# Will this change to a Trainium2 kernel pass its check?

The kernel runs 3 model parts in a row (vith, stable3, phimoe) on the 8 cores of one Trainium2 chip. It is written with Tile and Bass and kept as a source tree under src/, which a build step joins into one file. The check builds it, runs it in the instruction-level simulator with the race detector on, and compares the outputs with a reference. The source before the change passes.

## The change

~~~diff
--- a/src/schedule.py
+++ b/src/schedule.py
@@ -48,7 +48,8 @@
     for g in c.GROUPS:
         ln2.open_exchanges(env, g)
         ln2.clear(env, g)
-    attn.run(env, fold.Bias(env, (attend.MIX, *attend.WEIGHTS)).steps())
+    bias = fold.Bias(env, (attend.MIX, 0, 1)).steps()
+    attn.run(env, bias[0:5])
     for g in c.GROUPS:
         oproj.begin(env, g)
     for n in range(3):
@@ -61,7 +62,9 @@
     oproj.piece(env, c.R, 1)
     oproj.piece(env, c.R, 2)
     h2 = ln2.normalize(env, c.R)
-    warm.pe(env, 20, 0)
+    for step in bias[5:]:
+        step()
+    warm.pe(env, 10, 2)
     up.run(env, c.Z, [lambda: ln2.turned(env, c.R, h2), lambda: ln2.keep(env, c.R)], fold.weight_steps(env),
            lambda last: env.stream.start(moe_load.up(env, 0), after=last))
     lm_hand.open_exchanges(env)
~~~

## Review

The diff alters src/schedule.py near lines 48 to 66: it splits the steps of fold.Bias and shortens warm.pe. Which files in src/ define or call fold, Bias, weight_steps and warm.pe, and where is schedule.py importing them from?

~~~text
$ grep -rnE 'Bias\(|weight_steps|def pe\(|warm\.pe|import .*(fold|warm|attend)|WEIGHTS|MIX\b' src
src/stable3/config.py:7:MIX = ((0, 128), (128, 128), (256, 64))
src/stable3/layer.py:2:from src.common import attend, mm
src/stable3/attn.py:1:from src.common import attend, mm, turn
src/stable3/attn.py:35:        ps = env.bank(attend.WEIGHTS[j % 2], [128, PAIR, 256], name="s_rt3")
src/stable3/attn.py:58:        for n, (at, width) in enumerate(c.MIX):
src/stable3/fold.py:29:def weight_steps(env):
src/schedule.py:3:from src.common import attend, consts, warm
src/schedule.py:9:from src.stable3 import fold, hand as lm_hand, layer, load as lm_load, oproj as lm_oproj, plan as lm_plan, reduce as lm_reduce
src/schedule.py:37:    warm.pe(env, 22, 7)
src/schedule.py:51:    attn.run(env, fold.Bias(env, (attend.MIX, *attend.WEIGHTS)).steps())
src/schedule.py:64:    warm.pe(env, 20, 0)
src/schedule.py:65:    up.run(env, c.Z, [lambda: ln2.turned(env, c.R, h2), lambda: ln2.keep(env, c.R)], fold.weight_steps(env),
src/schedule.py:76:    warm.pe(env, 8, 3)
src/schedule.py:79:    warm.pe(env, 8, 6)
src/schedule.py:92:    warm.pe(env, 10, 2)
src/schedule.py:103:    warm.pe(env, 20, 0)
src/common/warm.py:7:def pe(env, n, bank):
src/common/attend.py:8:SCORES, WEIGHTS, ROWS, MIX = (0, 2), (4, 5), 6, 7
src/vith/attn.py:2:from src.common import attend, mm, turn
src/vith/attn.py:34:        ps = env.bank(attend.WEIGHTS[j % 2], [128, n, self.g.tokens], name="s_rt")
src/vith/attn.py:44:        ps = env.bank((attend.MIX, attend.SCORES[0])[n % 2], [128, c.HEADS, c.HD + 1], name="mix")
~~~

The result showed that src/schedule.py line 51 builds fold.Bias on banks MIX 7 and WEIGHTS 4, 5, that the change makes them 7, 0, 1, and that src/stable3/fold.py line 29 defines weight_steps. What do the Bias steps read, write and allocate, how many steps are there, and on which banks?

~~~text
$ cat -n src/stable3/fold.py | sed -n '1,65p'
1	from concourse import mybir
2	from src.common import mm
3	from src.common.env import F32
4	from src.stable3 import config as c
5	OP = mybir.AluOpType
6	ACT = mybir.ActivationFunctionType
7	STRIP = 32
8	def columns(env):
9	    b = env.b_cols = env.place("stable3.b_cols")
10	    env.nc.gpsimd.memset(b[:], 0.0)
11	    at = env.consts.first_column("stable3_b_a")
12	    env.nc.gpsimd.tensor_copy(b[:, :, 0], env.consts.columns[:, at:at + 2 * c.KT])
13	class Bias:
14	    def __init__(self, env, banks):
15	        self.env, self.banks = env, banks
16	        self.rows = env.bias3 = env.place("stable3.bias")
17	    def steps(self):
18	        return [lambda n=n, m=m: self._step(n, m) for n in range(3) for m in range(5)]
19	    def _step(self, n, m):
20	        env = self.env
21	        if m == 0:
22	            self.ps = env.bank(self.banks[n], [128, c.WIDTH], F32, "bias3")
23	        for x in range(4):
24	            k = 5 * x + m
25	            w = (env.w_lo, env.w_hi)[k // c.KT][:, n, k % c.KT, :]
26	            env.nc.tensor.matmul(self.ps[x * STRIP:(x + 1) * STRIP, :], env.b_cols[:, k, :], w, start=m == 0, stop=m == 4)
27	        if m == 4:
28	            mm.copy(env, "act", self.rows[:, n * c.WIDTH:(n + 1) * c.WIDTH], self.ps[:])
29	def weight_steps(env):
30	    return [lambda k=k: _weight(env, k) for k in range(c.KT)]
31	def _weight(env, k):
32	    lo, hi, gain = env.w_lo[:, :, k, :], env.w_hi[:, :, k, :], env.consts.column
33	    env.nc.scalar.activation(lo, lo, ACT.Copy, scale=gain("stable3_g_a", k))
34	    env.nc.vector.scalar_tensor_tensor(lo, hi, gain("stable3_g_a", c.KT + k), lo, op0=OP.mult, op1=OP.add)
~~~

fold.py lines 18 to 28 showed 15 steps: three banks of five steps, each closing with an act copy into stable3.bias; steps 5 to 14 use banks 0 and 1 after the change. What surrounds the two hunks in src/schedule.py, and what runs before and after line 64?

~~~text
$ cat -n src/schedule.py | sed -n '20,99p'
20	    print("arena peak", env.arena.peak)
21	    env.stream, env.rank0, env.moves = Stream(env), Rank0(env), {}
22	    env.x1, env.x1_parts, env.h2T_all, env.hidT, env.got, env.y0, env.got_mix, env.got3, env.w_in = {}, {}, {}, {}, {}, {}, {}, {}, {}
23	    with tc.manual_schedule(engines={PE, ACT, DVE, POOL}):
24	        begin(env)
25	        vith(env)
26	        stable3(env)
27	        phimoe(env)
28	def begin(env):
29	    env.consts = k = Consts(env)
30	    warm.begin(env)
31	    env.stream.start([k.columns_load(0)] + load.first(env) + [k.columns_load(1)] + lm_load.qkv(env) + load.rest(env) + lm_load.rest(env)
32	                     + moe_load.gates(env))
33	    load.own_rows(env)
34	    env.qkT = env.place("vith.qkT")
35	    attend.pad(env, env.qkT, 2)
36	    k.make_columns(0)
37	    warm.pe(env, 22, 7)
38	    front.begin(env)
39	def constants(env):
40	    env.consts.rest()
41	    env.consts.make_columns(1)
42	    fold.columns(env)
43	    for g in c.GROUPS:
44	        attn.open_exchange(env, g)
45	    route.constants(env)
46	def vith(env):
47	    front.run(env, constants)
48	    for g in c.GROUPS:
49	        ln2.open_exchanges(env, g)
50	        ln2.clear(env, g)
51	    attn.run(env, fold.Bias(env, (attend.MIX, *attend.WEIGHTS)).steps())
52	    for g in c.GROUPS:
53	        oproj.begin(env, g)
54	    for n in range(3):
55	        oproj.piece(env, c.Z, n)
56	    h2 = ln2.normalize(env, c.Z)
57	    oproj.piece(env, c.R, 0)
58	    ln2.turned(env, c.Z, h2)
59	    down.open_exchanges(env, c.Z)
60	    ln2.keep(env, c.Z)
61	    oproj.piece(env, c.R, 1)
62	    oproj.piece(env, c.R, 2)
63	    h2 = ln2.normalize(env, c.R)
64	    warm.pe(env, 20, 0)
65	    up.run(env, c.Z, [lambda: ln2.turned(env, c.R, h2), lambda: ln2.keep(env, c.R)], fold.weight_steps(env),
66	           lambda last: env.stream.start(moe_load.up(env, 0), after=last))
67	    lm_hand.open_exchanges(env)
68	    down.open_exchanges(env, c.R)
69	    layer.begin(env)
70	    sums = reduce.Reduce(env, c.Z, (0, 1, 2))
71	    down.run(env, c.Z, [lambda m=m: sums.begin(m) for m in range(3)])
72	    up.run(env, c.R)
73	    moe.prepare(env)
74	    for m in range(3):
75	        sums.finish(m)
76	    warm.pe(env, 8, 3)
77	    lm_hand.run(env, env.y0[c.Z][0:c.Z.own, :], (6, 7))
78	    down.run(env, c.R)
79	    warm.pe(env, 8, 6)
80	def stable3(env):
81	    moe.load_flag(env)
82	    for half in range(2):
83	        lm_oproj.open_exchanges(env, half)
84	    moe_hand.open_exchange(env)
85	    moe.open_exchanges(env)
86	    lm_reduce.begin(env)
87	    env.rank0.publish(env.outs[0], env.y0[c.Z][0:c.Z.own, :], 2, 4)
88	    last = layer.first_half(env, reduce.Reduce(env, c.R, (6, 7, 6)).all)
89	    env.stream.start(moe_load.up(env, 1), after=last)
90	    env.rank0.store()
91	    layer.second_half(env)
92	    warm.pe(env, 10, 2)
93	    lm_reduce.run(env, env.y0[c.Z], 0, (0, 1, 2, 3))
94	    parts = [layer.second_oproj(env, 0)]
95	    moe_hand.run(env)
96	    parts.append(layer.second_oproj(env, 1))
97	    for side, part in enumerate(parts):
98	        lm_oproj.send(env, 1, side, part)
99	    env.rank0.publish(env.outs[0], env.y0[c.R][0:c.R.own, :], 0, 2)
~~~

schedule.py lines 46 to 66 showed that steps 5 to 14 move behind oproj.piece and ln2.normalize, so stable3.b_cols, placed by fold.py line 9, is read later. Where are the lifetimes of stable3.b_cols and stable3.bias declared, and which lines hold the arena's plan and its clock?

~~~text
$ grep -rnE 'b_cols|bias3|stable3\.bias|"bias"|arena|def place|def bank|clock' src
src/stable3/plan.py:1:from src.common.arena import Buf
src/stable3/plan.py:7:    Buf("stable3.b_cols", (P, 2 * c.KT, 32), BF16, "start", "vith.qkv"),
src/stable3/plan.py:8:    Buf("stable3.bias", (P, 3 * c.WIDTH), BF16, "start", "stable3.first"),
src/stable3/fold.py:9:    b = env.b_cols = env.place("stable3.b_cols")
src/stable3/fold.py:16:        self.rows = env.bias3 = env.place("stable3.bias")
src/stable3/fold.py:22:            self.ps = env.bank(self.banks[n], [128, c.WIDTH], F32, "bias3")
src/stable3/fold.py:26:            env.nc.tensor.matmul(self.ps[x * STRIP:(x + 1) * STRIP, :], env.b_cols[:, k, :], w, start=m == 0, stop=m == 4)
src/stable3/qkv.py:13:            env.nc.tensor.matmul(ps[n][:], env.consts.strips[:], env.bias3[:, n * c.WIDTH:(n + 1) * c.WIDTH], start=True, stop=False)
src/schedule.py:4:from src.common.arena import Arena
src/schedule.py:16:    sbuf = stack.enter_context(tc.tile_pool(name="arena", bufs=1))
src/schedule.py:19:    env.arena = Arena(sbuf, psum, bufs, SBUF_BYTES)
src/schedule.py:20:    print("arena peak", env.arena.peak)
src/common/rank0.py:15:        env.arena.count += 1
src/common/rank0.py:16:        whole = env.nc.dram_tensor(f"rows_{env.arena.count}", [CORES * rows, width], BF16)
src/common/rank0.py:18:        with env.tc.collective(replica_groups=GROUPS, shared_outs=[whole[:, :]], sems=1, stream=f"rank0.{env.arena.count}") as cc:
src/common/warm.py:1:from src.common.arena import Buf
src/common/arena.py:4:from src.common import clock
src/common/arena.py:23:        return clock.at(self.first), clock.at(self.last)
src/common/arena.py:54:    def place(self, name, copy=0):
src/common/arena.py:60:    def bank(self, first, shape, dtype, name="ps"):
src/common/consts.py:2:from src.common.arena import Buf
src/common/env.py:14:    arena: object = None
src/common/env.py:20:    def place(self, name, copy=0):
src/common/env.py:21:        return self.arena.place(name, copy)
src/common/env.py:22:    def bank(self, first, shape, dtype=F32, name="ps"):
src/common/env.py:23:        return self.arena.bank(first, shape, dtype, name)
src/vith/plan.py:1:from src.common.arena import Buf
src/phimoe/plan.py:2:from src.common.arena import Buf
src/build.py:3:The modules import each other as usual, by full path: "from src.common.arena import place", "from src.common import arena".
src/build.py:181:    def place(name):
~~~

src/stable3/plan.py line 7 declares stable3.b_cols from start to vith.qkv and line 8 stable3.bias to stable3.first; the arena lies in src/common/arena.py. How does the arena place buffers whose lifetimes are disjoint?

~~~text
$ cat -n src/common/arena.py | sed -n '1,75p'
1	import random
2	from dataclasses import dataclass
3	from concourse import mybir
4	from src.common import clock
5	BANK = 2048
6	GRAIN = 64
7	@dataclass(frozen=True)
8	class Buf:
9	    name: str
10	    shape: tuple
11	    dtype: object
12	    first: str
13	    last: str
14	    copies: int = 1
15	    @property
16	    def bytes(self):
17	        n = mybir.dt.size(self.dtype)
18	        for d in self.shape[1:]:
19	            n *= d
20	        return -(-n // GRAIN) * GRAIN
21	    @property
22	    def life(self):
23	        return clock.at(self.first), clock.at(self.last)
24	def _fit(bufs):
25	    placed, offsets = [], {}
26	    for b in bufs:
27	        size, (lo, hi) = b.bytes * b.copies, b.life
28	        assert lo <= hi, f"{b.name}: lives backwards"
29	        at = 0
30	        for o, n in sorted((o, n) for o, n, (s, e) in placed if s <= hi and lo <= e):
31	            if at + size <= o:
32	                break
33	            at = max(at, o + n)
34	        placed.append((at, size, (lo, hi)))
35	        offsets[b.name] = at
36	    return offsets, max(o + n for o, n, _ in placed)
37	def solve(bufs, limit):
38	    rng = random.Random(1)
39	    by_size = sorted(bufs, key=lambda b: (-b.bytes * b.copies, b.name))
40	    best = _fit(by_size)
41	    for _ in range(400):
42	        if best[1] <= limit:
43	            break
44	        best = min(best, _fit(sorted(by_size, key=lambda b: -b.bytes * b.copies * rng.uniform(0.5, 2))), key=lambda f: f[1])
45	    assert best[1] <= limit, f"the buffers need {best[1]} bytes of {limit}"
46	    return best
47	class Arena:
48	    def __init__(self, sbuf, psum, bufs, limit):
49	        self.sbuf, self.psum = sbuf, psum
50	        self.bufs = {b.name: b for b in bufs}
51	        assert len(self.bufs) == len(bufs), "two buffers of one name"
52	        self.offsets, self.peak = solve(bufs, limit)
53	        self.count = 0
54	    def place(self, name, copy=0):
55	        b = self.bufs[name]
56	        assert 0 <= copy < b.copies
57	        self.count += 1
58	        label = f"{name.replace('.', '_')}_{self.count}"
59	        return self.sbuf.tile(list(b.shape), b.dtype, name=label, tag=label, offset=self.offsets[name] + copy * b.bytes)
60	    def bank(self, first, shape, dtype, name="ps"):
61	        self.count += 1
62	        label = f"{name}_{self.count}"
63	        return self.psum.tile(list(shape), dtype, name=label, tag=label, offset=first * BANK)
~~~

src/stable3/plan.py line 7 gives stable3.b_cols the lifetime start to vith.qkv, and arena.py lines 4 and 23 ask the clock. What names does the clock hold in order, and which buffers in src/ are declared with which first and last times?

~~~text
$ grep -rnE 'Buf\(|^ORDER|^TIMES|"vith\.qkv"|"start"' src
src/stable3/plan.py:5:    Buf("stable3.w_lo", (P, 3, c.KT, c.WIDTH), BF16, "start", "stable3.first"),
src/stable3/plan.py:6:    Buf("stable3.w_hi", (P, 3, c.KT, c.WIDTH), BF16, "start", "vith.down.z"),
src/stable3/plan.py:7:    Buf("stable3.b_cols", (P, 2 * c.KT, 32), BF16, "start", "vith.qkv"),
src/stable3/plan.py:8:    Buf("stable3.bias", (P, 3 * c.WIDTH), BF16, "start", "stable3.first"),
src/stable3/plan.py:9:    Buf("stable3.w_o", (P, 3, c.DIM), BF16, "start", "phimoe.hand"),
src/stable3/plan.py:10:    Buf("stable3.trig", (P, 2, c.TILES, c.ROPE), BF16, "start", "stable3.first"),
src/stable3/plan.py:11:    Buf("stable3.zn", (c.OWN, c.HALF), BF16, "stable3.hand", "stable3.hand"),
src/stable3/plan.py:12:    Buf("stable3.zT", (P, c.KT // 2, c.OWN), BF16, "stable3.hand", "stable3.hand", 2),
src/stable3/plan.py:13:    Buf("stable3.zT_all", (P, 8, c.KT // 2, c.OWN), BF16, "vith.up.z", "stable3.qkv", 2),
src/stable3/plan.py:14:    Buf("stable3.hT", (P, c.KT, P), BF16, "stable3.hand", "stable3.first", c.TILES),
src/stable3/plan.py:15:    Buf("stable3.qk", (P, 2 * c.HEADS, c.HD), BF16, "stable3.qkv", "stable3.first", 4),
src/stable3/plan.py:16:    Buf("stable3.turned", (P, 4, 2 * c.HEADS, c.ROPE), BF16, "stable3.qkv", "stable3.first", 2),
src/stable3/plan.py:17:    Buf("stable3.v", (P, c.TILES, c.HEADS, c.HD + 1), BF16, "vith.down.z", "stable3.attn"),
src/stable3/plan.py:18:    Buf("stable3.qkT", (P, 2 * c.HEADS, c.TOKENS), BF16, "vith.down.z", "stable3.attn"),
src/stable3/plan.py:19:    Buf("stable3.pT", (P, c.HEADS, c.PT[-1]), BF16, "stable3.first", "stable3.attn"),
src/stable3/plan.py:20:    Buf("stable3.mix", (P, c.WIDTH), BF16, "stable3.first", "stable3.attn", 2),
src/stable3/plan.py:21:    Buf("stable3.mixT", (P, 3, c.TOKENS), BF16, "vith.down.z", "phimoe.hand"),
src/stable3/plan.py:22:    Buf("stable3.part.0", (P, 2, c.DIM // 2), BF16, "stable3.first", "phimoe.hand", 2),
src/stable3/plan.py:23:    Buf("stable3.got.0", (P, 2, c.DIM // 2), BF16, "vith.up.r", "phimoe.hand", 2),
src/stable3/plan.py:24:    Buf("stable3.part.1", (P, 2, c.DIM // 2), BF16, "stable3.attn", "stable3.reduce", 2),
src/stable3/plan.py:25:    Buf("stable3.got.1", (P, 2, c.DIM // 2), BF16, "stable3.first", "stable3.reduce", 2),
src/stable3/plan.py:26:    Buf("stable3.y1.0", (P, c.DIM), BF16, "stable3.first", "phimoe.reduce"),
src/stable3/plan.py:27:    Buf("stable3.y1.1", (P, c.DIM), BF16, "stable3.reduce", "phimoe.reduce"),
src/common/clock.py:2:    "start",
src/common/clock.py:3:    "vith.qkv", "vith.attn.z", "vith.attn.r",
src/common/warm.py:3:BUFFERS = (Buf("warm", (P, 512), BF16, "start", "end"),)
src/common/consts.py:14:    Buf("ident", (P, P), BF16, "start", "end"),
src/common/consts.py:15:    Buf("neg_ident", (P, P), BF16, "start", "stable3.attn"),
src/common/consts.py:16:    Buf("ones", (1, P), BF16, "start", "end"),
src/common/consts.py:17:    Buf("neg_half", (P, 1), F32, "start", "end"),
src/common/consts.py:18:    Buf("sel", (P, 2 * SEL + 16), BF16, "start", "end"),
src/common/consts.py:19:    Buf("mask_tr", (P, P), BF16, "start", "stable3.attn"),
src/common/consts.py:20:    Buf("mask_rt", (P, P), BF16, "start", "stable3.attn"),
src/common/consts.py:21:    Buf("raw", (P, WIDTH), BF16, "start", "vith.attn.z", 2),
src/common/consts.py:22:    Buf("columns", (P, WIDTH), F32, "start", "end"),
src/common/consts.py:23:    Buf("strips", (P, P), BF16, "start", "stable3.first"),
src/vith/plan.py:5:    Buf("vith.x", (P, c.DIM), BF16, "start", "vith.qkv", 6),
src/vith/plan.py:6:    Buf("vith.xn", (P, c.DIM), BF16, "vith.qkv", "vith.qkv", 4),
src/vith/plan.py:7:    Buf("vith.hT", (P, c.KT, c.TOKENS), BF16, "vith.qkv", "vith.qkv"),
src/vith/plan.py:8:    Buf("vith.w_qkv", (P, 3, c.KT, 160), BF16, "start", "vith.qkv"),
(88 lines in all)
~~~

arena.py lines 30 to 34 let buffers with disjoint lifetimes share bytes, and clock.py lines 2 and 3 put vith.attn.z after vith.qkv, where stable3.b_cols ends. The output stopped at src/vith/plan.py line 8. Which vith buffers there begin after vith.qkv and could lie on stable3.b_cols, and how large are they?

~~~text
$ cat -n src/vith/plan.py | sed -n '1,45p'
1	from src.common.arena import Buf
2	from src.common.env import BF16, P
3	from src.vith import config as c
4	ONCE = (
5	    Buf("vith.x", (P, c.DIM), BF16, "start", "vith.qkv", 6),
6	    Buf("vith.xn", (P, c.DIM), BF16, "vith.qkv", "vith.qkv", 4),
7	    Buf("vith.hT", (P, c.KT, c.TOKENS), BF16, "vith.qkv", "vith.qkv"),
8	    Buf("vith.w_qkv", (P, 3, c.KT, 160), BF16, "start", "vith.qkv"),
9	    Buf("vith.b_qkv", (1, c.QKV), BF16, "start", "vith.qkv"),
10	    Buf("vith.qk", (P, 320), BF16, "vith.qkv", "vith.qkv", 3),
11	    Buf("vith.v", (P, c.TILES, c.HEADS, c.HD + 1), BF16, "vith.qkv", "vith.attn.r"),
12	    Buf("vith.qkT", (P, 4, c.TOKENS), BF16, "start", "vith.attn.r"),
13	    Buf("vith.mix", (P, 160), BF16, "vith.attn.z", "vith.attn.r", 3),
14	    Buf("vith.w_oA", (P, 8, c.DIM), BF16, "start", "vith.oproj.r"),
15	    Buf("vith.w_oB", (P, 2, c.DIM), BF16, "start", "vith.oproj.r"),
16	    Buf("vith.b_o", (1, c.DIM), BF16, "start", "vith.oproj.r"),
17	    Buf("vith.b_down", (64, c.DIM), BF16, "start", "vith.up.z"),
18	    Buf("vith.w_up", (P, c.KT, c.FF), BF16, "start", "vith.up.r"),
19	    Buf("vith.w_down", (P, c.FT, c.DIM), BF16, "start", "vith.down.r"),
20	)
21	def _group(g):
22	    def at(stage):
23	        return "stable3.qkv" if (stage, g) == ("reduce", c.R) else f"vith.{stage}.{g.name}"
24	    last = "stable3.reduce" if g is c.Z else "phimoe.hand"
25	    turned = at("ln2") if g is c.Z else "vith.up.z"
26	    return (
27	        Buf(g.buf("pT"), (P, c.HEADS, c.TILES, g.tokens), BF16, "vith.attn.z", at("attn")),
28	        Buf(g.buf("mixA"), (P, 8, g.own), BF16, at("attn"), at("oproj")),
29	        Buf(g.buf("mixB"), (32, 8, g.own), BF16, at("attn"), at("oproj")),
30	        Buf(g.buf("gotA"), (P, 8, g.own), BF16, "start", at("oproj")),
31	        Buf(g.buf("gotB"), (P, 2, g.own), BF16, "start", at("oproj")),
32	        Buf(g.buf("x_own"), (g.own, c.DIM), BF16, "start", at("oproj")),
33	        Buf(g.buf("x1_hi"), (P, c.DIM), BF16, "vith.attn.z", at("reduce")),
34	        Buf(g.buf("x1_lo"), (P, c.DIM), BF16, "vith.attn.z", at("reduce")),
35	        Buf(g.buf("h2"), (g.own, c.DIM), BF16, at("ln2"), turned),
36	        Buf(g.buf("h2T"), (P, c.KT // 2, g.own), BF16, at("ln2"), turned, 2),
37	        Buf(g.buf("h2T_all"), (P, 8, c.KT // 2, g.own), BF16, "vith.attn.z", at("up"), 2),
38	        Buf(g.buf("hidT"), (P, c.FT, g.tokens), BF16, at("up"), at("down")),
39	        Buf(g.buf("part"), (P, g.tiles, 512), BF16, at("down"), at("reduce"), 3),
40	        Buf(g.buf("got"), (P, g.tiles, 512), BF16, "vith.ln2.z", at("reduce"), 3),
41	        Buf(g.buf("y0"), (P, c.DIM), BF16, "vith.ln2.r", last),
42	    )
43	BUFFERS = ONCE + _group(c.Z) + _group(c.R)
~~~

vith/plan.py lines 13, 27 to 29 and 33 to 42 declare buffers that begin at vith.attn.z or later and may be fitted over stable3.b_cols, which is now read after ln2. That is the first hazard; banks 0 and 1 are the second. What does the library do when a tile is allocated at an offset over a tile that is read later?

~~~text
$ grep -rnE 'overlap|released tile|after release|use.after|stale|evict' docs
(library or docs, not printed)
~~~

The grep pointed to docs/trainium-docs/programming-models/02-tile.md line 48: tiles with offsets may overlap and the first write of a later tile waits for the last use of the tiles written before it on the bytes they share. What do lines 44 to 52 say of a read of the old tile that comes after that first write?

~~~text
$ cat -n docs/trainium-docs/programming-models/02-tile.md | sed -n '44,52p'
(library or docs, not printed)
~~~

02-tile.md line 48 has a later tile's first write wait for the last use of an earlier-written tile on the same bytes and says nothing of an overwritten old tile, so a late read of stable3.b_cols can put a cycle behind an early write. From arena.py lines 16 to 46: which stages, dimensions, limit and phimoe buffers decide the bytes of stable3.b_cols?

~~~text
$ grep -rnE '^    "[a-z]|^(DIM|KT|TOKENS|OWN|TILES|FF|FT|HEADS|HD|WIDTH|HALF|QKV|ROPE|PT|Z|R|Z, R|SBUF_BYTES|SEL)\b.* = |= Group\(|Buf\("phimoe|    Buf\("moe|bufs = ' src
src/stable3/config.py:1:TOKENS, DIM, HALF = 512, 2560, 1280
src/stable3/config.py:2:TILES, KT = 4, HALF // 128
src/stable3/config.py:3:HEADS, HD, ROPE = 4, 80, 10
src/stable3/config.py:4:WIDTH = HEADS * HD
src/stable3/config.py:6:OWN = 64
src/stable3/config.py:8:PT = (0, 512, 896, 1152, 1280)
src/schedule.py:12:SBUF_BYTES = 205 * 1024
src/schedule.py:15:    bufs = consts.BUFFERS + warm.BUFFERS + plan.BUFFERS + lm_plan.BUFFERS + moe_plan.BUFFERS
src/common/clock.py:2:    "start",
src/common/clock.py:3:    "vith.qkv", "vith.attn.z", "vith.attn.r",
src/common/clock.py:4:    "vith.oproj.z", "vith.ln2.z", "vith.oproj.r", "vith.ln2.r",
src/common/clock.py:5:    "vith.up.z", "vith.down.z", "vith.up.r", "vith.reduce.z", "stable3.hand", "vith.down.r",
src/common/clock.py:6:    "stable3.qkv", "stable3.first", "stable3.attn", "phimoe.hand",
src/common/clock.py:7:    "phimoe.up", "stable3.reduce", "phimoe.down", "phimoe.reduce",
src/common/clock.py:8:    "end",
src/common/arena.py:50:        self.bufs = {b.name: b for b in bufs}
src/common/consts.py:11:WIDTH = sum(n for _, n in COLUMNS)
src/common/consts.py:12:SEL, EARLY = 48, 2
src/vith/config.py:2:TOKENS, DIM = 768, 1280
src/vith/config.py:3:TILES, KT = TOKENS // 128, DIM // 128
src/vith/config.py:4:HEADS, HD = 2, 80
src/vith/config.py:5:QKV = 3 * HEADS * HD
src/vith/config.py:6:FF, FT = 640, 5
src/vith/config.py:24:Z, R = Group("z", 2, 4), Group("r", 0, 2)
src/phimoe/config.py:1:TOKENS, DIM, KT = 256, 2048, 16
src/phimoe/config.py:5:OWN = 32
src/phimoe/config.py:6:FT = 7
src/phimoe/config.py:8:HALF = DIM // HALVES
src/phimoe/plan.py:7:    Buf("phimoe.w_in.0", (P, c.KT, 2 * c.FF), BF16, "vith.up.z", "phimoe.up"),
src/phimoe/plan.py:8:    Buf("phimoe.w_in.1", (P, c.KT, 2 * c.FF), BF16, "stable3.first", "phimoe.up"),
src/phimoe/plan.py:9:    Buf("phimoe.w_down", (P, 4, c.DIM // 4), BF16, "phimoe.hand", "phimoe.down", 4 * c.EXPERTS),
src/phimoe/plan.py:10:    Buf("phimoe.gates", (P, 2, c.EXPERTS), BF16, "start", "phimoe.down"),
src/phimoe/plan.py:11:    Buf("phimoe.route", (P, 6, 2, c.EXPERTS), F32, "vith.up.z", "phimoe.down"),
src/phimoe/plan.py:12:    Buf("phimoe.upper", (P, P), BF16, "start", "vith.down.z"),
src/phimoe/plan.py:13:    Buf("phimoe.all_ones", (P, P), BF16, "start", "vith.down.z"),
src/phimoe/plan.py:14:    Buf("phimoe.iota", (P, c.CHUNK), F32, "start", "phimoe.down"),
src/phimoe/plan.py:15:    Buf("phimoe.sel", (P, 2, SLOTS), BF16, "vith.up.z", "phimoe.down", 2),
src/phimoe/plan.py:16:    Buf("phimoe.spread", (P, 2, SLOTS), BF16, "vith.up.z", "phimoe.down"),
src/phimoe/plan.py:17:    Buf("phimoe.back", (SLOTS, 2, P), BF16, "vith.up.z", "phimoe.down", 2),
src/phimoe/plan.py:18:    Buf("phimoe.flag", (1, 1), mybir.dt.int32, "vith.up.z", "phimoe.down"),
(50 lines in all)
~~~

clock.py lines 2 to 8 put eight stages before vith.up.z, and the limit is 205 * 1024 bytes; phimoe FF and some sizes were not shown, so the bytes of stable3.b_cols stay open. From vith/plan.py lines 27 to 42 and schedule.py lines 46 to 66: where are the vith tiles placed, and which banks does each stage take?

~~~text
$ grep -rnE 'env\.place\(|def (run|clear|open_exchange|normalize|turned|keep|piece|begin)|env\.bank\(|step|memset' src/vith
src/vith/down.py:5:def open_exchanges(env, g):
src/vith/down.py:6:    env.got[g] = [env.place(g.buf("got"), m) for m in range(3)]
src/vith/down.py:9:def run(env, g, between=()):
src/vith/down.py:11:        part = env.place(g.buf("part"), m)
src/vith/down.py:13:            ps = env.bank(BANKS[(g.tiles * m + n) % 3], [128, width], name="down")
src/vith/reduce.py:6:        y0 = env.y0[g] = env.place(g.buf("y0"))
src/vith/reduce.py:8:            env.nc.gpsimd.memset(y0[c.Z.own:, :], 0.0)
src/vith/reduce.py:9:    def begin(self, m):
src/vith/reduce.py:11:        ps, cols = env.bank(self.banks[m], [g.own, width], name="y0"), slice(at, at + width)
src/vith/config.py:26:def cuts(width=DIM, step=512):
src/vith/config.py:27:    return [(c, min(step, width - c)) for c in range(0, width, step)]
src/vith/ln2.py:5:def normalize(env, g):
src/vith/ln2.py:7:    h2 = env.place(g.buf("h2"))
src/vith/ln2.py:16:def open_exchanges(env, g):
src/vith/ln2.py:17:    env.h2T_all[g] = [env.place(g.buf("h2T_all"), x) for x in range(2)]
src/vith/ln2.py:20:def turned(env, g, h2):
src/vith/ln2.py:23:        h2T = env.place(g.buf("h2T"), x)
src/vith/ln2.py:24:        ps = [env.bank(bank, [128, n, g.own], BF16, "h2T") for bank in (6 if g is c.Z else 2, 7)]
src/vith/ln2.py:31:def keep(env, g):
src/vith/ln2.py:39:def clear(env, g):
src/vith/ln2.py:40:    env.x1_parts[g] = env.place(g.buf("x1_hi")), env.place(g.buf("x1_lo"))
src/vith/ln2.py:44:                env.nc.gpsimd.memset(part[row:row * 2, :], 0.0)
src/vith/front.py:11:    def normalize(self):
src/vith/front.py:13:        self.xn = env.place("vith.xn", self.i % 4)
src/vith/front.py:22:        ps = [env.bank(TURN[first // 4 + odd], [128, len(ks) // 2, 256], BF16, "hT") for odd in range(2)]
src/vith/front.py:30:    nc, ps = env.nc, env.bank(QKV[i % 2], [128, c.QKV], name="qkv")
src/vith/front.py:34:    qk = env.place("vith.qk", i % 3)
src/vith/front.py:40:    pt = env.bank(HEADS[i % 2], [c.HD, 4, 128], BF16, "qkT")
src/vith/front.py:44:def begin(env):
src/vith/front.py:45:    env.hT, env.v = env.place("vith.hT"), env.place("vith.v")
src/vith/front.py:51:def run(env, constants):
src/vith/front.py:66:    env.nc.vector.memset(env.v[:, :, :, c.HD:c.HD + 1], 1.0)
src/vith/attn.py:16:            self.env.pT[self.g] = self.env.place(self.g.buf("pT"))
src/vith/attn.py:20:        ps = env.bank(attend.SCORES[n % 2], [128, 2, 512], name="s_tr")
src/vith/attn.py:26:        ps = env.bank(attend.ROWS, [128, len(self.heads), g.tokens], name="max_row")
src/vith/attn.py:34:        ps = env.bank(attend.WEIGHTS[j % 2], [128, n, self.g.tokens], name="s_rt")
src/vith/attn.py:41:        self.sendA, self.sendB = env.place(g.buf("mixA")), env.place(g.buf("mixB"))
src/vith/attn.py:44:        ps = env.bank((attend.MIX, attend.SCORES[0])[n % 2], [128, c.HEADS, c.HD + 1], name="mix")
src/vith/attn.py:47:        rows = self.rows[n] = env.place("vith.mix", n % 3)
src/vith/attn.py:51:        pA, pB = (env.bank(attend.SCORES[1] + x, [128, 128], BF16, "mixT") for x in range(2))
(55 lines in all)
~~~

The vith lines showed banks 6, 2 and 7 for h2T (ln2.py line 24), h2T_all placed by ln2.open_exchanges (line 17) and x1 parts by ln2.clear (line 40), both called before attn.run at schedule.py line 51. For the fit of stable3.b_cols among them: what sizes and lifetimes have the phimoe buffers that arena.py sorts and places first?

~~~text
$ grep -rnE '^[A-Z][A-Z, _0-9]* = |Buf\(' src/phimoe
src/phimoe/config.py:1:TOKENS, DIM, KT = 256, 2048, 16
src/phimoe/config.py:2:EXPERTS, FF = 2, 448
src/phimoe/config.py:3:CHUNK, CHUNKS = 64, TOKENS // 64
src/phimoe/config.py:4:EPS = 1e-6
src/phimoe/config.py:5:OWN = 32
src/phimoe/config.py:6:FT = 7
src/phimoe/config.py:7:HALVES = 2
src/phimoe/config.py:8:HALF = DIM // HALVES
src/phimoe/expert.py:4:ACT = mybir.ActivationFunctionType
src/phimoe/route.py:5:OP = mybir.AluOpType
src/phimoe/route.py:6:AX = mybir.AxisListType
src/phimoe/route.py:7:GATE, MASK, POS, SLOT, TOTAL = range(5)
src/phimoe/plan.py:5:SLOTS = c.EXPERTS * c.CHUNK
src/phimoe/plan.py:6:BUFFERS = (
src/phimoe/plan.py:7:    Buf("phimoe.w_in.0", (P, c.KT, 2 * c.FF), BF16, "vith.up.z", "phimoe.up"),
src/phimoe/plan.py:8:    Buf("phimoe.w_in.1", (P, c.KT, 2 * c.FF), BF16, "stable3.first", "phimoe.up"),
src/phimoe/plan.py:9:    Buf("phimoe.w_down", (P, 4, c.DIM // 4), BF16, "phimoe.hand", "phimoe.down", 4 * c.EXPERTS),
src/phimoe/plan.py:10:    Buf("phimoe.gates", (P, 2, c.EXPERTS), BF16, "start", "phimoe.down"),
src/phimoe/plan.py:11:    Buf("phimoe.route", (P, 6, 2, c.EXPERTS), F32, "vith.up.z", "phimoe.down"),
src/phimoe/plan.py:12:    Buf("phimoe.upper", (P, P), BF16, "start", "vith.down.z"),
src/phimoe/plan.py:13:    Buf("phimoe.all_ones", (P, P), BF16, "start", "vith.down.z"),
src/phimoe/plan.py:14:    Buf("phimoe.iota", (P, c.CHUNK), F32, "start", "phimoe.down"),
src/phimoe/plan.py:15:    Buf("phimoe.sel", (P, 2, SLOTS), BF16, "vith.up.z", "phimoe.down", 2),
src/phimoe/plan.py:16:    Buf("phimoe.spread", (P, 2, SLOTS), BF16, "vith.up.z", "phimoe.down"),
src/phimoe/plan.py:17:    Buf("phimoe.back", (SLOTS, 2, P), BF16, "vith.up.z", "phimoe.down", 2),
src/phimoe/plan.py:18:    Buf("phimoe.flag", (1, 1), mybir.dt.int32, "vith.up.z", "phimoe.down"),
src/phimoe/plan.py:19:    Buf("phimoe.hn", (c.OWN, c.DIM), BF16, "phimoe.hand", "phimoe.hand"),
src/phimoe/plan.py:20:    Buf("phimoe.h_all", (P, 2, c.DIM), BF16, "stable3.first", "phimoe.down"),
src/phimoe/plan.py:21:    Buf("phimoe.hT", (P, c.KT, SLOTS), BF16, "phimoe.up", "phimoe.down"),
src/phimoe/plan.py:22:    Buf("phimoe.silu", (P, 4, c.CHUNK), F32, "phimoe.up", "phimoe.down", c.EXPERTS),
src/phimoe/plan.py:23:    Buf("phimoe.hid", (P, 4, c.CHUNK), BF16, "phimoe.up", "phimoe.down", 2 * c.EXPERTS),
src/phimoe/plan.py:24:    Buf("phimoe.y", (SLOTS, c.DIM), BF16, "phimoe.up", "phimoe.down"),
src/phimoe/plan.py:25:    Buf("phimoe.extra", (P, 2, c.DIM), BF16, "phimoe.up", "phimoe.down"),
src/phimoe/plan.py:26:    Buf("phimoe.part", (P, 2, c.HALF), BF16, "phimoe.down", "phimoe.reduce", c.HALVES),
src/phimoe/plan.py:27:    Buf("phimoe.got", (P, 2, c.HALF), BF16, "stable3.first", "phimoe.reduce", c.HALVES),
src/phimoe/plan.py:28:    Buf("phimoe.y2", (c.OWN, c.HALF), BF16, "phimoe.reduce", "phimoe.reduce", c.HALVES),
~~~

The last lines gave FF 448, EXPERTS 2 and the late phimoe lifetimes. Working arena.py's first fit by hand puts vith h2T_all of group R at likely 170752 to 175872 and stable3.b_cols at likely 172672 to 173952, inside it. The engine that announces the exchange in ln2.py and attn.run were not read, so both stay open. Does the check stop on a cycle of waits?

## Verdict

1. Steps 5 to 14 of fold.Bias move from attn.run (schedule.py line 51) to after ln2.normalize of R (line 63). Their matmuls read stable3.b_cols (fold.py line 26), so its last use moves there too.
2. stable3/plan.py line 7 still ends b_cols at vith.qkv. arena.py lines 30 to 34 may give its bytes to a buffer starting at vith.attn.z, such as h2T_all of R (vith/plan.py line 37).
3. First fit by hand puts that h2T_all likely at 170752 to 175872 (2 copies of 8*5*32*2 bytes) and b_cols (20*32*2 = 1280 bytes) likely at 172672, after vith.qk. The offsets were not printed.
4. 02-tile.md line 48: where offset tiles share bytes, the first write of the later tile waits for the earlier-written tile's last use. ln2.open_exchanges and ln2.clear precede attn.run (schedule.py lines 48 to 50). If opening must announce the bytes free, it now waits for step 14, after ln2.turned of Z on the tensor engine. The gpsimd memsets of ln2.clear (ln2.py line 44) may stand behind that wait, while ln2 likely needs the x1 parts: a cycle. The announcing engine was not read, so this is open but weighs most.
5. w_lo and w_hi live past up.z and weight_steps still follow step 14: closed. Banks 0 and 1 are taken after attn; the remaining holders were not all read: open, likely harmless.

Forecast: deadlock.

## The check

~~~text
tile_stack_vith_stable3_phimoe.py: 44 modules, 1491 lines
E   concourse.bass_interp.DeadlockException: Deadlock detected!
E   Tile phimoe_w_down_371_2998 (needed by I-5190, InstRemoteWaitInc from src/common/stream.py:12) is waiting for a slot of tag 'phimoe_w_down_371' (without tag= or offset=, a tile's tag is its name) of pool 'arena' (bufs=1); live tiles on the bytes of that tag's free slots: stable3_w_lo_16_127.
E   Tile phimoe_w_down_365_2992 (needed by I-5184, InstRemoteWaitInc from src/common/stream.py:12) is waiting for a slot of tag 'phimoe_w_down_365' (without tag= or offset=, a tile's tag is its name) of pool 'arena' (bufs=1); live tiles on the bytes of that tag's free slots: stable3_w_lo_16_127.
E   Tile phimoe_w_down_369_2996 (needed by I-5188, InstRemoteWaitInc from src/common/stream.py:12) is waiting for a slot of tag 'phimoe_w_down_369' (without tag= or offset=, a tile's tag is its name) of pool 'arena' (bufs=1); live tiles on the bytes of that tag's free slots: stable3_w_lo_16_127.
E   Tile phimoe_w_down_367_2994 (needed by I-5186, InstRemoteWaitInc from src/common/stream.py:12) is waiting for a slot of tag 'phimoe_w_down_367' (without tag= or offset=, a tile's tag is its name) of pool 'arena' (bufs=1); live tiles on the bytes of that tag's free slots: stable3_w_lo_16_127.
E   Tile vith_pT_r_121_779 (needed by I-823, InstActivation from src/common/attend.py:18) is waiting for a slot of tag 'vith_pT_r_121' (without tag= or offset=, a tile's tag is its name) of pool 'arena' (bufs=1); live tiles on the bytes of that tag's free slots: stable3_b_cols_55_474.
E   Tile mixT_133_851 (needed by I-853, InstMatmult from src/common/turn.py:3) is waiting for a slot of tag 'mixT_133' (without tag= or offset=, a tile's tag is its name) of pool 'banks' (bufs=1); live tiles on the bytes of that tag's free slots: mixT_128_824.
E   If tiles on the same bytes must be live at the same time, give one of them other bytes, for example with offset= or a larger ring window.
Core 0 deadlocked waiting for tile slot phimoe_w_down_371_2998 (space=SB, bytes=524288, tag=Some("phimoe_w_down_371_arena_95")) in I-5190
Core 0 deadlocked waiting for tile slot phimoe_w_down_365_2992 (space=SB, bytes=524288, tag=Some("phimoe_w_down_365_arena_95")) in I-5184
Core 0 deadlocked waiting for tile slot phimoe_w_down_369_2996 (space=SB, bytes=524288, tag=Some("phimoe_w_down_369_arena_95")) in I-5188
Core 0 deadlocked waiting for tile slot phimoe_w_down_367_2994 (space=SB, bytes=524288, tag=Some("phimoe_w_down_367_arena_95")) in I-5186
Core 0 deadlocked waiting for tile slot vith_pT_r_121_779 (space=SB, bytes=786432, tag=Some("vith_pT_r_121_arena_95")) in I-823
Core 0 deadlocked waiting for tile slot mixT_133_851 (space=PSUM, bytes=262144, tag=Some("mixT_133_banks_98")) in I-853
(cores stuck: [0]; every core's waits and its program are in check.log)
1 failed
~~~

## Finding the cause

The check stopped at the build with a deadlock: vith_pT_r waits for bytes on which stable3_b_cols is live, so the overlapping tile is pT of R, and the hand fit with h2T_all was wrong in that. In src/vith/attn.py, whose lines place pT and mixT: where are the bias steps called, and when does pT of R start relative to them?

~~~text
$ cat -n src/vith/attn.py | sed -n '8,85p'
8	    def __init__(self, env, g, heads):
9	        self.env, self.g, self.heads = env, g, heads
10	        self.q, self.k = env.qkT, env.qkT[:, c.HEADS:, :]
11	    def fronts(self):
12	        self.m = self.env.small.tile([128, len(self.heads), self.g.tiles], BF16, name="row_max")
13	        return [lambda x=x, n=n: self._front(x, n) for x in range(len(self.heads)) for n in range(self.g.tiles)]
14	    def backs(self):
15	        if self.heads[0] == 0:
16	            self.env.pT[self.g] = self.env.place(self.g.buf("pT"))
17	        return [lambda j=j: self._back(j) for j in range(c.TILES)]
18	    def _front(self, x, n):
19	        env, h, here = self.env, self.heads[x], slice((self.g.first + n) * 128, (self.g.first + n + 1) * 128)
20	        ps = env.bank(attend.SCORES[n % 2], [128, 2, 512], name="s_tr")
21	        for y in range(2):
22	            env.nc.tensor.matmul(ps[:, y, 0:384], self.q[:, h, here], self.k[:, h, y * 384:(y + 1) * 384], start=True, stop=True)
23	        attend.row_max(env, self.m[:, x, n:n + 1], ps[:, :, 0:384])
24	    def rows(self):
25	        env, g, first = self.env, self.g, self.heads[0]
26	        ps = env.bank(attend.ROWS, [128, len(self.heads), g.tokens], name="max_row")
27	        row = ps[attend.ROW:attend.ROW + 1, :, :]
28	        for x in range(len(self.heads)):
29	            for n in range(g.tiles):
30	                attend.max_to_row(env, row[:, x, n * 128:(n + 1) * 128], self.m[:, x, n:n + 1])
31	        mm.copy(env, "act", self.q[attend.ROW:attend.ROW + 1, first:first + len(self.heads), g.cols], row)
32	    def _back(self, j):
33	        env, first, n = self.env, self.heads[0], len(self.heads)
34	        ps = env.bank(attend.WEIGHTS[j % 2], [128, n, self.g.tokens], name="s_rt")
35	        for x, h in enumerate(self.heads):
36	            env.nc.tensor.matmul(ps[:, x, :], self.k[:, h, j * 128:(j + 1) * 128], self.q[:, h, self.g.cols], start=True, stop=True)
37	        attend.weights(env, env.pT[self.g][:, first:first + n, j, :], ps[:], c.SCALE)
38	class Mix:
39	    def __init__(self, env, g):
40	        self.env, self.g, self.rows = env, g, {}
41	        self.sendA, self.sendB = env.place(g.buf("mixA")), env.place(g.buf("mixB"))
42	    def values(self, n):
43	        env, pT = self.env, self.env.pT[self.g]
44	        ps = env.bank((attend.MIX, attend.SCORES[0])[n % 2], [128, c.HEADS, c.HD + 1], name="mix")
45	        for h in range(c.HEADS):
46	            mm.group(env, ps[:, h, :], [(pT[:, h, j, n * 128:(n + 1) * 128], env.v[:, j, h, :]) for j in range(c.TILES)])
47	        rows = self.rows[n] = env.place("vith.mix", n % 3)
48	        attend.divide(env, rows[:].rearrange("p (h e) -> p h e", h=c.HEADS), ps[:], c.HEADS, c.HD)
49	    def turn(self, n):
50	        env, rows = self.env, self.rows[n]
51	        pA, pB = (env.bank(attend.SCORES[1] + x, [128, 128], BF16, "mixT") for x in range(2))
52	        turn.block(env, pA[:], rows[:, 0:128])
53	        turn.block(env, pB[0:32, :], rows[:, 128:160])
54	        own = slice(16 * n, 16 * n + 16)
55	        mm.copy(env, "act", self.sendA[:, :, own], pA[:].rearrange("p (s b) -> p s b", b=16))
56	        mm.copy(env, "dve", self.sendB[:, :, own], pB[0:32, :].rearrange("p (s b) -> p s b", b=16))
57	    def send(self):
58	        self.env.moves[self.g, "mix"].send(("rearrange", self.sendA, "R p S j -> S p R j", {}),
59	                                           ("rearrange", self.sendB, "R (x b) S j -> S (R b) x j", {"b": 16}))
60	def open_exchange(env, g):
61	    env.got_mix[g] = env.place(g.buf("gotA")), env.place(g.buf("gotB"))
62	    env.moves[g, "mix"] = Exchange(env, *env.got_mix[g])
63	def run(env, fillers):
64	    env.pT = {}
65	    z0, z1, r = Unit(env, c.Z, (0,)), Unit(env, c.Z, (1,)), Unit(env, c.R, (0, 1))
66	    attend.weave(z0.fronts(), fillers)
67	    front = z1.fronts()
68	    front[0]()
69	    z0.rows()
70	    attend.weave(front[1:], z0.backs())
71	    front = r.fronts()
72	    front[0]()
73	    z1.rows()
74	    attend.weave(front[1:], z1.backs())
75	    z, back = Mix(env, c.Z), r.backs()
76	    z.values(0)
77	    r.rows()
78	    z.values(1)
79	    for n in range(4):
80	        back[n]()
81	        z.turn(n)
82	        if n < 2:
83	            z.values(n + 2)
84	    z.send()
85	    back[4]()
~~~

attn.py line 66 weaves the bias steps into z0.fronts, before line 16 places pT, that of Z at line 70 and that of R at line 75; so the old order had read b_cols before pT of R began. Which stages name banks 0, 1 and 2 near the moved steps?

~~~text
$ grep -rnE 'def weave|BANKS|env\.bank\(|TURN\b.*=|QKV, |HEADS = \(' src
src/stable3/reduce.py:14:            ps = env.bank(banks[(3 * side + n) % len(banks)], [32, width], name="y1")
src/stable3/hand.py:16:        zT, pt = env.place("stable3.zT", x), env.bank(banks[x], [128, N, c.OWN], BF16, "zT")
src/stable3/attn.py:17:        ps = env.bank(attend.SCORES[n], [128, PAIR, 512], name="s_tr3")
src/stable3/attn.py:24:        ps = self.env.bank(bank, [128, PAIR, 256], name="max_row3")
src/stable3/attn.py:35:        ps = env.bank(attend.WEIGHTS[j % 2], [128, PAIR, 256], name="s_rt3")
src/stable3/attn.py:50:        ps = env.bank(bank, [128, c.HEADS, c.HD + 1], name="mix3")
src/stable3/attn.py:57:        pt = env.bank(bank, [128, 3, 128], BF16, "mixT3")
src/stable3/fold.py:22:            self.ps = env.bank(self.banks[n], [128, c.WIDTH], F32, "bias3")
src/stable3/qkv.py:12:            ps[n] = env.bank(self.banks[n], [128, c.WIDTH], name="qkv3")
src/stable3/qkv.py:24:        pt = env.bank(bank, [c.HD, 2 * c.HEADS, 128], BF16, "qkT3")
src/stable3/oproj.py:15:            ps = env.bank(banks[(2 * n + i) % len(banks)], [128, width], name="o3")
src/common/warm.py:8:    ps = env.bank(bank, [P, 512], name="warm")
src/common/attend.py:23:def weave(fronts, backs):
src/vith/down.py:4:BANKS = (4, 5, 7)
src/vith/down.py:13:            ps = env.bank(BANKS[(g.tiles * m + n) % 3], [128, width], name="down")
src/vith/reduce.py:11:        ps, cols = env.bank(self.banks[m], [g.own, width], name="y0"), slice(at, at + width)
src/vith/ln2.py:24:        ps = [env.bank(bank, [128, n, g.own], BF16, "h2T") for bank in (6 if g is c.Z else 2, 7)]
src/vith/front.py:4:TURN, QKV, HEADS = (0, 1, 2, 7), (3, 4), (5, 6)
src/vith/front.py:22:        ps = [env.bank(TURN[first // 4 + odd], [128, len(ks) // 2, 256], BF16, "hT") for odd in range(2)]
src/vith/front.py:30:    nc, ps = env.nc, env.bank(QKV[i % 2], [128, c.QKV], name="qkv")
src/vith/front.py:40:    pt = env.bank(HEADS[i % 2], [c.HD, 4, 128], BF16, "qkT")
src/vith/attn.py:20:        ps = env.bank(attend.SCORES[n % 2], [128, 2, 512], name="s_tr")
src/vith/attn.py:26:        ps = env.bank(attend.ROWS, [128, len(self.heads), g.tokens], name="max_row")
src/vith/attn.py:34:        ps = env.bank(attend.WEIGHTS[j % 2], [128, n, self.g.tokens], name="s_rt")
src/vith/attn.py:44:        ps = env.bank((attend.MIX, attend.SCORES[0])[n % 2], [128, c.HEADS, c.HD + 1], name="mix")
src/vith/attn.py:51:        pA, pB = (env.bank(attend.SCORES[1] + x, [128, 128], BF16, "mixT") for x in range(2))
src/vith/up.py:5:BANKS = {c.Z: (6, 0, 1, 3, 4), c.R: (6, 3, 6, 3, 6)}
src/vith/up.py:14:            self.ps[f] = env.bank(BANKS[g][f], [128, 8, g.own], name="up")
src/vith/oproj.py:3:    env.x1[g] = [env.bank((0 if g is c.Z else 3) + n, [g.own, width], name="x1") for n, (_, width) in enumerate(c.cuts())]
src/phimoe/expert.py:8:        ps = env.bank(banks[first // 4 % len(banks)], [128, 4, 2 * c.CHUNK], name="hT3")
src/phimoe/expert.py:19:    ps = env.bank(bank, [128, c.FT, c.CHUNK], name="up3")
src/phimoe/expert.py:30:    ps = env.bank(bank, [2 * c.CHUNK, 512], name="down3")
src/phimoe/expert.py:37:    ps = env.bank(bank, [128, 512], name="back3")
src/phimoe/layer.py:34:        ps, at = env.bank(2 * half + n, [c.OWN, 512], name="y2"), half * c.HALF + n * 512
src/phimoe/route.py:21:    ps = env.bank(bank, [128, 3, c.EXPERTS], F32, "route")
src/phimoe/route.py:35:    pt = env.bank(bank, [2 * c.CHUNK, 2, 128], BF16, "back")
~~~

attn.py line 66 hands the fillers to attend.weave in src/common/attend.py; line 8 of that file names the banks. What does weave do when there are five fillers against four fronts instead of fifteen?

~~~text
$ cat -n src/common/attend.py | sed -n '1,60p'
1	from concourse import mybir
2	from src.common import mm, turn
3	from src.common.env import BF16, F32
4	OP = mybir.AluOpType
5	AX = mybir.AxisListType
6	ACT = mybir.ActivationFunctionType
7	ROW = 96
8	SCORES, WEIGHTS, ROWS, MIX = (0, 2), (4, 5), 6, 7
9	def pad(env, qkT, heads):
10	    env.nc.gpsimd.memset(qkT[64:128, :, :], 0.0)
11	    env.nc.gpsimd.memset(qkT[ROW:ROW + 1, heads:2 * heads, :], 1.0)
12	def row_max(env, out, scores):
13	    axis = AX.XY if len(scores.shape) == 3 and out.shape[-1] == 1 else AX.X
14	    env.nc.vector.tensor_reduce(out, scores, axis=axis, op=OP.max)
15	def max_to_row(env, ps, m):
16	    env.nc.tensor.matmul(ps, m, env.consts.neg_ident[:], start=True, stop=True)
17	def weights(env, out, scores, scale):
18	    env.nc.scalar.activation(out, scores, ACT.Exp, scale=scale)
19	def divide(env, out, ps, heads, width):
20	    inv = env.small.tile([128, heads, 1], F32, name="inv")
21	    env.nc.vector.reciprocal(inv[:], ps[:, :, width:width + 1])
22	    env.nc.vector.tensor_mul(out, ps[:, :, 0:width], inv[:].to_broadcast([128, heads, width]))
23	def weave(fronts, backs):
24	    total, done = len(fronts), 0
25	    for n, back in enumerate(backs):
26	        while done < total and done * len(backs) <= n * total:
27	            fronts[done]()
28	            done += 1
29	        back()
30	    for front in fronts[done:]:
31	        front()
~~~

attend.py lines 23 to 31 run five fillers against any number of fronts. oproj.py line 3 gives Z banks 0 to 2 and R banks 3 to 5; ln2.keep of Z (schedule.py line 60) precedes the moved steps. The remaining cause is the lifetime in stable3/plan.py line 7. Does the build order the kernel once b_cols keeps its bytes until vith.ln2.r?

The build names tile vith_pT_r, needed by the activation of attend.py line 18, waiting for bytes on which stable3_b_cols is live. stable3/plan.py line 7 ends b_cols at vith.qkv, so arena.py lines 30 to 34 lay it over pT of R, which begins at vith.attn.z (vith/plan.py line 27). Before the change, attn.py line 66 wove all 15 bias steps into z0.fronts, ahead of every backs step of lines 70 to 85. The change's bias[5:] loop after ln2.normalize of R reads b_cols again (fold.py line 26). So the exp of R's attention waits for those reads, while the matmuls stand behind Z and R attention output on the tensor queue: a cycle. The mixT wait is likely its tensor-queue end, and the w_down waits on w_lo follow from the halt.

~~~diff
--- a/src/stable3/plan.py
+++ b/src/stable3/plan.py
@@ -4,7 +4,7 @@
 BUFFERS = (
     Buf("stable3.w_lo", (P, 3, c.KT, c.WIDTH), BF16, "start", "stable3.first"),
     Buf("stable3.w_hi", (P, 3, c.KT, c.WIDTH), BF16, "start", "vith.down.z"),
-    Buf("stable3.b_cols", (P, 2 * c.KT, 32), BF16, "start", "vith.qkv"),
+    Buf("stable3.b_cols", (P, 2 * c.KT, 32), BF16, "start", "vith.ln2.r"),
     Buf("stable3.bias", (P, 3 * c.WIDTH), BF16, "start", "stable3.first"),
     Buf("stable3.w_o", (P, 3, c.DIM), BF16, "start", "phimoe.hand"),
     Buf("stable3.trig", (P, 2, c.TILES, c.ROPE), BF16, "start", "stable3.first"),
~~~

The kernel likely passes: b_cols shares no bytes with a buffer alive up to vith.ln2.r, and the moved steps end before up.run starts. The open risks are that the buffers no longer fit 205 * 1024 bytes, or that another lifetime is exposed by the new layout.

~~~text
tile_stack_vith_stable3_phimoe.py: 44 modules, 1491 lines
Relative error of output 0 in the simulator: 3.467e-03
Relative error of output 1 in the simulator: 5.079e-03
Relative error of output 2 in the simulator: 6.134e-03
1 passed
~~~

## Why

Ten bias steps moved behind ln2.normalize of R; their matmuls read stable3.b_cols (fold.py line 26), declared only to vith.qkv. In the first check the build stopped: the Exp that writes vith_pT_r (attend.py line 18) waited for bytes on which stable3_b_cols was live. By 02-tile.md line 48, where tiles placed by offset overlap, Tile holds back a tile's first write until the last use of the earlier-written tiles on its bytes. mixT_133 waited for mixT_128, whose act copy (attn.py line 55) follows that Exp in program order; the moved matmuls follow mixT_133. Extending the lifetime to vith.ln2.r, with the steps still moved, passed; the mixT link was not tested by itself.

Here, b_cols reads placed in program order after the first write of pT of R on shared bytes deadlocked; reads placed before it, or separate bytes, held.

Read before the verdict: src/stable3/fold.py:1-65, src/schedule.py:20-99, src/common/arena.py:1-75, src/vith/plan.py:1-45, docs/trainium-docs/programming-models/02-tile.md:44-52.
